# Will this change to a Trainium2 kernel pass its check?

The kernel runs 3 model parts in a row (nomic, lumina, bloom560) on the 8 cores of one Trainium2 chip. It is written with Tile and Bass and kept as a source tree under src/, which a build step joins into one file. The check builds it, runs it in the instruction-level simulator with the race detector on, and compares the outputs with a reference. The source before the change passes.

## The change

~~~diff
--- a/src/common/attention.py
+++ b/src/common/attention.py
@@ -78,8 +78,9 @@
         self.turned = self.free["low", i % 2] = pipe.mark("tensor", last)
     def copy_rows(self, i, b):
         nc, pipe = self.nc, self.pipe
-        pipe.wait("scalar", self.turned)
-        made = pipe.mark("scalar", nc.scalar.copy(b.q[64:65, b.q0 : b.q0 + b.w], self.mix[i % 2][64:65, : b.w]))
+        engine, copy = ("vector", nc.vector.tensor_copy) if self.single else ("scalar", nc.scalar.copy)
+        pipe.wait(engine, self.turned)
+        made = pipe.mark(engine, copy(b.q[64:65, b.q0 : b.q0 + b.w], self.mix[i % 2][64:65, : b.w]))
         self.ready[i] = self.free["mix", i % 2] = made
     def next_st(self):
         slot = self.n_st % 2
@@ -123,7 +124,7 @@
             self.nc.tensor.matmul(self.mix[1][:], self.consts.ident, self.consts.low[:].rearrange("p m n -> p (m n)"), start=True, stop=True)
     def run(self, blocks):
         tiles, self.waiting = self.nk // P, []
-        turn_at = lambda i: tiles // 2 if i else tiles - 3
+        turn_at = lambda i: tiles - 4 if i else tiles - 3
         plan = []
         for i in range(1, len(blocks)):
             units, last = self.score_units(i, blocks[i]), turn_at(i - 1) - 3
@@ -146,6 +147,8 @@
                 self.end(i - 1, blocks[i - 1], (0, 2, 3).index(t))
             if t == turn_at(i) + 1 and i + 1 < len(blocks):
                 self.copy_rows(i + 1, blocks[i + 1])
+            if t in (1, 3):
+                take(g)
             if g + 2 < len(steps):
                 self.scores_t(*steps[g + 2])
             add()
--- a/src/lumina/ahead.py
+++ b/src/lumina/ahead.py
@@ -5,7 +5,7 @@
         self.own_mod, self.fold, self.vecs = own_mod, fold, vecs
         self.tables = tables.Tables(nc, arena, consts, nat, vecs)
     def hooks(self):
-        return {0: self._begin, 8: self._modulate, **self.tables.hooks(9), 17: self._columns, **self.fold.hooks(18)}
+        return {0: self._begin, **self.tables.hooks(4), 11: self._modulate, 17: self._columns, **self.fold.hooks(18)}
     def _begin(self):
         self.own_mod.multiply((0, 1))
         self.own_mod.load()
--- a/src/lumina/qkv.py
+++ b/src/lumina/qkv.py
@@ -3,7 +3,7 @@
 from src.lumina.config import BLOCK, COLS, HALF_CHUNKS, HEADS, TOKENS
 from src.lumina.fold import V
 TILES = ((2, "qk"), (1, "k"), (0, "q"))
-UNITS_BEHIND = {5: 1, 6: 1, 7: 1, 8: 1}
+UNITS_BEHIND = {5: 1, 6: 1, 7: 2}
 class Heads:
     def __init__(self, nc, arena, consts, x, fold, tables):
         self.nc, self.consts, self.x = nc, consts, x
@@ -85,6 +85,8 @@
         self.pv = att.mix[1][:, : 2 * COLS].rearrange("p (t n) -> p t n", t=2)
         att.n_score = 1
         for s in range(n + 3):
+            if 0 <= s - 3 < n:
+                self.place(s - 3)
             if 0 <= s - 1 < n:
                 self.norm(s - 1)
             if s < n:
@@ -93,13 +95,13 @@
                 self.rotate(s - 2)
             if 2 <= s < 2 + TOKENS // P // 2:
                 self.values(2 * (s - 2))
-            if 0 <= s - 3 < n:
-                self.place(s - 3)
-            if 0 <= s - 1 < n:
+            if s == n - 1:
                 self.apply(s - 1)
             att.free["score", 0], att.free["score", 1] = self.at("ln", n - 1), self.at("normed", n - 2)
             for _ in range(UNITS_BEHIND.get(s, 0)):
                 maxima.pop(0)()
+            if 0 <= s - 1 < n and s != n - 1:
+                self.apply(s - 1)
         for i in range(2):
             att.free["st", i] = self.marks["home1", n - 2 + i]
             att.free["prob", i], att.free["inv", i] = self.marks["turned", n - 1], self.marks["normed", n - 1]
--- a/src/nomic/attend.py
+++ b/src/nomic/attend.py
@@ -2,7 +2,6 @@
 from src.common.attention import Attention, Block, halves
 from src.common.kinds import ALU, BF, P
 from src.nomic.config import BLOCK, KEY_CHUNK, MAIN, QUERY_BLOCKS, REST, SCALE, SHARED_BLOCKS, TOKENS
-VALUES_BEHIND = (1, 3, 5)
 def _own_store(send, q0, w):
     n = REST if q0 < 256 else MAIN
     if q0 < 256:
@@ -32,10 +31,11 @@
     pipe.begin()
     with tc.tile_critical(name="n_att", done=pipe.done):
         att.begin()
-        for n, unit in enumerate(att.score_units(0, blocks[0])):
+        values = heads.values(att)
+        for unit in att.score_units(0, blocks[0]):
             unit()
-            if n in VALUES_BEHIND:
-                heads.values(att, VALUES_BEHIND.index(n))
+            next(values)
+        list(values)
         att.run(blocks)
         pipe.close(att.tiles() + [(v, ("tensor", "scalar")), (consts.mask, ("vector",)), *[(x, ("tensor", "vector", "scalar")) for x in q],
                                   *[(x, ("tensor", "vector")) for x in [*k, *twins[0], *twins[1]]],
--- a/src/nomic/qkv.py
+++ b/src/nomic/qkv.py
@@ -36,7 +36,7 @@
         span = slice(n0, n0 + w)
         homes = [x[0:64, span] for x in self.k] if which else [self.q[0][0:64, span], self.both[64:128, span]]
         for h, home in enumerate(homes):
-            (nc.scalar.copy if u % 2 else nc.vector.tensor_copy)(home, ps[64 * h : 64 * h + 64])
+            (nc.vector.tensor_copy if u in (2, 4) else nc.scalar.copy)(home, ps[64 * h : 64 * h + 64])
     def shared_half(self):
         nc, high = self.nc, slice(64, 128)
         for at, lo, hi, n in ((128, 256, 768, 512), (0, 0, 128, 128)):
@@ -44,16 +44,21 @@
             for i, first in enumerate((lo, hi)):
                 nc.tensor.matmul(ps[:], self.pick[high, i, high], self.both[high, first : first + n], start=i == 0, stop=i == 1)
             nc.scalar.copy(self.q[1][0:64, at : at + n], ps[:])
-    def values(self, att, g):
-        nc, pipe, t0, slot = self.nc, att.pipe, 4 * g, g % 2
-        n, ps = min(4, TILES - t0), att.mix[slot][:].rearrange("p (t n) -> p t n", n=P)
-        pipe.wait("tensor", att.free.get(("mix", slot)))
-        for t in range(n):
-            tok = slice((t0 + t) * P, (t0 + t + 1) * P)
-            last = project.accumulate(nc, ps[:, t, :], ((self.xt[:, c, tok], self.sel[2][:, c, :]) for c in range(CHUNKS)))
-        pipe.wait("scalar", pipe.mark("tensor", last))
-        nc.scalar.copy(self.v[:, t0 : t0 + n, 0, 0:64], ps[:, :n, 0:64])
-        att.free["mix", slot] = pipe.mark("scalar", nc.scalar.copy(self.v[:, t0 : t0 + n, 1, 64:128], ps[:, :n, 64:128]))
+    def values(self, att):
+        nc, pipe = self.nc, att.pipe
+        for t0 in range(0, TILES, 4):
+            slot, n = t0 // 4 % 2, min(4, TILES - t0)
+            ps = att.mix[slot][:].rearrange("p (t n) -> p t n", n=P)
+            pipe.wait("tensor", att.free.get(("mix", slot)))
+            for t in range(n):
+                tok = slice((t0 + t) * P, (t0 + t + 1) * P)
+                last = project.accumulate(nc, ps[:, t, :], ((self.xt[:, c, tok], self.sel[2][:, c, :]) for c in range(CHUNKS)))
+                if t < n - 1:
+                    yield
+            pipe.wait("scalar", pipe.mark("tensor", last))
+            nc.scalar.copy(self.v[:, t0 : t0 + n, 0, 0:64], ps[:, :n, 0:64])
+            att.free["mix", slot] = pipe.mark("scalar", nc.scalar.copy(self.v[:, t0 : t0 + n, 1, 64:128], ps[:, :n, 64:128]))
+            yield
     def run(self, tiles, raw, tables):
         nc = self.nc
         project.keep_warm(nc, self.arena, self.consts, "turn", 16, 1)
@@ -66,11 +71,14 @@
             for i in range(2):
                 nc.vector.tensor_scalar(self.pick[:, i, :], self.consts.ident, self.consts.mask[:, i : i + 1], None, ALU.mult)
         units = [(which, n) for which in (0, 1) for n in range(len(SPANS))]
+        project.keep_warm(nc, self.arena, self.consts, "turn", 20, 1)
         select(0)
         base.widen(0)
         self.project(*units[0])
         self.project(*units[1])
         select(1)
+        select(2)
+        pick()
         self.cos = base.turn(0, "tab")
         base.widen(1)
         self.project(*units[2])
@@ -84,9 +92,6 @@
                 self.project(*units[u + 4])
             if u:
                 self.place(u - 1, *units[u - 1])
-            if u == 1:
-                pick()
             if u == 3:
                 self.shared_half()
-                select(2)
 
~~~

## Review

The diff touches the attention pipeline, the lumina hooks and qkv, and the nomic qkv and values. The first question is how src/common/attention.py sets marks and waits before the change.

~~~text
$ cat -n src/common/attention.py | sed -n '1,80p'
1	from typing import Any, Callable, NamedTuple
2	from src.common.kinds import ACT, ALU, AX, BF, EXP_SET, F32, P
3	class Block(NamedTuple):
4	    q: Any
5	    k: Any
6	    v: Callable
7	    q0: int
8	    w: int
9	    top: bool
10	    store: Callable
11	    home: Any = None
12	    twin: Any = None
13	def halves(top):
14	    low, high = slice(0, 64), slice(64, 128)
15	    return (low, high) if top else (high, low)
16	class Attention:
17	    def __init__(self, arena, pipe, consts, tag, nk, chunk, scale, prob1=None):
18	        self.nc, self.pipe, self.consts, self.nk, self.chunk, self.scale = arena.nc, pipe, consts, nk, chunk, scale
19	        self.score = [arena.bank(f"score{i}", [P, 1024]) for i in range(2)]
20	        self.st = [arena.bank(f"st{i}", [P, 512]) for i in range(2)]
21	        self.mix = [arena.bank(f"mix{i}", [P, 512]) for i in range(2)]
22	        self.probs = [arena.tile(f"{tag}_prob{i}", [P, nk // P, 512], BF) for i in range(1 if prob1 else 2)]
23	        self.prob = [[tile[:, t, :] for t in range(nk // P)] for tile in self.probs] + ([prob1] if prob1 else [])
24	        self.inv = [arena.tile(f"{tag}_inv{i}", [P, 512], F32) for i in range(2)]
25	        self.single = nk == chunk
26	        self.neg = None if self.single else arena.tile(tag + "_neg", [P, 2, nk // chunk, 4], F32)
27	        self.low = arena.tile(tag + "_low", [P, 2, 4], BF)
28	        self.maxima, self.ready, self.twinned = {}, {}, {}
29	        self.twins_free = None
30	        self.free = {}
31	        self.n_score = self.n_st = 0
32	        self.stored = {}
33	    def tiles(self):
34	        all3 = ("tensor", "vector", "scalar")
35	        out = [(t, ("tensor", "vector")) for t in self.score] + [(t, ("tensor", "vector", "scalar")) for t in self.probs]
36	        out += [(t, all3) for t in self.st]
37	        out += [(t, all3) for t in self.mix] + [(t, ("vector", "scalar")) for t in self.inv]
38	        out += [] if self.single else [(self.neg, ("vector",))]
39	        return out + [(self.low, ("tensor", "vector")), (self.consts.low, ("tensor",))]
40	    def score_units(self, i, b):
41	        def unit(t, c):
42	            slot = self.n_score % 2
43	            self.n_score += 1
44	            ps = self.score[slot]
45	            self.pipe.wait("tensor", self.free.get(("score", slot)))
46	            rows, half = slice(b.q0 + t * P, b.q0 + (t + 1) * P), self.chunk // 2
47	            both = ps[:].rearrange("p (h n) -> p h n", h=2)[:, :, :half]
48	            split = i > 0
49	            if split:
50	                self.pipe.wait("tensor", self.twinned[id(b.twin)])
51	            for h in range(2):
52	                part, k0 = slice(64 * h, 64 * h + 64) if split else slice(0, P), c * self.chunk + h * half
53	                q, k = (b.twin[0], b.twin[1][part, c * half : (c + 1) * half]) if split and h else (b.q, b.k[part, k0 : k0 + half])
54	                last = self.nc.tensor.matmul(both[:, h], q[part, rows], k, start=True, stop=True)
55	            self.pipe.wait("vector", self.pipe.mark("tensor", last), self.free.get(("low", i % 2)) if self.single else None)
56	            out = self.low[:, i % 2, t : t + 1] if self.single else self.neg[:, i % 2, c, t : t + 1]
57	            best = self.nc.vector.reduce_max(out, both, AX.XY, negate=True)
58	            self.free["score", slot] = self.maxima[i] = self.pipe.mark("vector", best)
59	        return [lambda t=t, c=c: unit(t, c) for c in range(self.nk // self.chunk) for t in range(b.w // P)]
60	    def make_twin(self, b):
61	        half = self.chunk // 2
62	        q, k = (x[64:128, :] for x in b.twin)
63	        src = b.k[0:64, :].rearrange("p (c h n) -> p c h n", h=2, n=half)[:, :, 1]
64	        self.pipe.wait("vector", self.twins_free)
65	        self.nc.vector.tensor_copy(q, b.q[0:64, :])
66	        last = self.nc.vector.tensor_copy(k.rearrange("p (c n) -> p c n", n=half), src)
67	        self.twinned[id(b.twin)] = self.pipe.mark("vector", last)
68	    def rows(self, i, b):
69	        nc, pipe, n, ps = self.nc, self.pipe, b.w // P, self.mix[i % 2]
70	        low, made = self.low[:, i % 2, :n], self.maxima[i]
71	        if not self.single:
72	            neg = self.neg[:, i % 2]
73	            pipe.wait("vector", made, self.free.get(("low", i % 2)))
74	            made = pipe.mark("vector", nc.vector.tensor_tensor(low, neg[:, 0, :n], neg[:, 1, :n], ALU.min))
75	        pipe.wait("tensor", made, self.free.get(("mix", i % 2)))
76	        for t in range(n):
77	            last = nc.tensor.matmul(ps[64:65, t * P : (t + 1) * P], low[:, t : t + 1], self.consts.ident, start=True, stop=True)
78	        self.turned = self.free["low", i % 2] = pipe.mark("tensor", last)
79	    def copy_rows(self, i, b):
80	        nc, pipe = self.nc, self.pipe
~~~

score_units, rows and copy_rows are explicit-wait code; self.turned and free["mix"] are single records. Next question: how run orders rows, copy_rows, scores_t and end, where turn_at and take matter.

~~~text
$ cat -n src/common/attention.py | sed -n '79,158p'
79	    def copy_rows(self, i, b):
80	        nc, pipe = self.nc, self.pipe
81	        pipe.wait("scalar", self.turned)
82	        made = pipe.mark("scalar", nc.scalar.copy(b.q[64:65, b.q0 : b.q0 + b.w], self.mix[i % 2][64:65, : b.w]))
83	        self.ready[i] = self.free["mix", i % 2] = made
84	    def next_st(self):
85	        slot = self.n_st % 2
86	        self.n_st += 1
87	        self.pipe.wait("tensor", self.free.get(("st", slot)))
88	        return slot, self.st[slot]
89	    def scores_t(self, i, b, t):
90	        slot, ps = self.next_st()
91	        self.pipe.wait("tensor", self.ready[i])
92	        one = self.nc.tensor.matmul(ps[:, : b.w], b.k[:, t * P : (t + 1) * P], b.q[:, b.q0 : b.q0 + b.w], start=True, stop=True)
93	        self.waiting.append((slot, self.pipe.mark("tensor", one)))
94	    def step(self, i, b, t, tiles):
95	        nc, pipe, (slot, done) = self.nc, self.pipe, self.waiting.pop(0)
96	        mix, prob = self.mix[i % 2], self.prob[i % 2]
97	        pipe.wait("scalar", done, self.free.get(("prob", i % 2)) if t == 0 else None)
98	        made = pipe.mark("scalar", nc.scalar.activation(prob[t][:, : b.w], self.st[slot][:, : b.w], ACT.Exp, scale=self.scale))
99	        self.free["st", slot] = made
100	        def add():
101	            pipe.wait("tensor", made, self.free.get(("mix", i % 2)) if t == 0 else None)
102	            last = nc.tensor.matmul(mix[:, : b.w], b.v(t), prob[t][:, : b.w], start=t == 0, stop=t == tiles - 1)
103	            if t == tiles - 1:
104	                self.free["prob", i % 2] = pipe.mark("tensor", last)
105	        return add
106	    def end(self, i, b, part):
107	        nc, pipe, (good, sums) = self.nc, self.pipe, halves(b.top)
108	        mix, inv = self.mix[i % 2], self.inv[i % 2]
109	        if part == 0:
110	            pipe.wait("scalar", self.free["prob", i % 2], self.free.get(("inv", i % 2)))
111	            self.inverted = pipe.mark("scalar", nc.scalar.activation(inv[good, : b.w], mix[sums, : b.w], ACT.Ln))
112	        elif part == 1:
113	            pipe.wait("scalar", self.inverted)
114	            self.inverted = pipe.mark("scalar", nc.scalar.activation(inv[good, : b.w], inv[good, : b.w], ACT.Exp, scale=-1.0))
115	        else:
116	            pipe.wait("vector", self.inverted)
117	            last = pipe.mark("vector", b.store(nc.vector, mix[good, : b.w], inv[good, : b.w]))
118	            self.free["mix", i % 2] = self.free["inv", i % 2] = last
119	            self.stored[id(b.home)] = (b.home, last)
120	    def begin(self, warm=0):
121	        self.nc.scalar.preload_act_table_set(EXP_SET)
122	        for _ in range(warm):
123	            self.nc.tensor.matmul(self.mix[1][:], self.consts.ident, self.consts.low[:].rearrange("p m n -> p (m n)"), start=True, stop=True)
124	    def run(self, blocks):
125	        tiles, self.waiting = self.nk // P, []
126	        turn_at = lambda i: tiles // 2 if i else tiles - 3
127	        plan = []
128	        for i in range(1, len(blocks)):
129	            units, last = self.score_units(i, blocks[i]), turn_at(i - 1) - 3
130	            first = tiles if i > 1 else last + 2
131	            plan += [(tiles * (i - 1) + last - (len(units) - 1 - n) * first // len(units), unit) for n, unit in enumerate(units)]
132	            if all(b.twin is not blocks[i].twin for b in blocks[1:i]):
133	                plan.insert(max(0, len(plan) - len(units) - 2), (plan[max(0, len(plan) - len(units) - 2)][0], lambda b=blocks[i]: self.make_twin(b)))
134	        def take(g):
135	            while plan and plan[0][0] <= g:
136	                plan.pop(0)[1]()
137	        self.rows(0, blocks[0])
138	        self.copy_rows(0, blocks[0])
139	        steps = [(i, b, t) for i, b in enumerate(blocks) for t in range(tiles)]
140	        for step in steps[:2]:
141	            self.scores_t(*step)
142	        take(-1)
143	        for g, (i, b, t) in enumerate(steps):
144	            add = self.step(i, b, t, tiles)
145	            if i and t in (0, 2, 3):
146	                self.end(i - 1, blocks[i - 1], (0, 2, 3).index(t))
147	            if t == turn_at(i) + 1 and i + 1 < len(blocks):
148	                self.copy_rows(i + 1, blocks[i + 1])
149	            if g + 2 < len(steps):
150	                self.scores_t(*steps[g + 2])
151	            add()
152	            take(g)
153	            if t == turn_at(i) and i + 1 < len(blocks):
154	                self.rows(i + 1, blocks[i + 1])
155	        for part in range(3):
156	            self.end(i, b, part)
157	def bufs(make, tag, nk, chunk, first, last, probs=2):
158	    out = [make(f"{tag}_prob{i}", nk // P * 1024, first, last) for i in range(probs)]
~~~

Lines 79 to 156 show the loop: rows at turn_at, copy_rows one step later before scores_t two steps ahead. This listing asks which files src/ contains, for the pipe, nomic and lumina modules.

~~~text
$ wc -l src/*
     1 src/NAME
    18 src/banks.py
    83 src/bloom560/attend.py
    25 src/bloom560/cache.py
     6 src/bloom560/config.py
    75 src/bloom560/inputs.py
    53 src/bloom560/mlp.py
    44 src/bloom560/plan.py
   206 src/build.py
    48 src/common/arena.py
   161 src/common/attention.py
    48 src/common/consts.py
    15 src/common/exchange.py
    46 src/common/gather.py
    52 src/common/glu.py
    11 src/common/kinds.py
    62 src/common/norm.py
    11 src/common/partner.py
    26 src/common/pipe.py
    14 src/common/project.py
    40 src/common/rope.py
    49 src/common/stream.py
    14 src/common/transpose.py
    29 src/common/vectors.py
    17 src/lumina/ahead.py
    35 src/lumina/attend.py
    10 src/lumina/config.py
    44 src/lumina/fold.py
    45 src/lumina/mix.py
    25 src/lumina/mlp.py
    64 src/lumina/modulation.py
    18 src/lumina/normed.py
     8 src/lumina/output.py
    47 src/lumina/plan.py
   113 src/lumina/qkv.py
    20 src/lumina/tables.py
    32 src/lumina/weights.py
    17 src/main.py
    45 src/nomic/attend.py
    10 src/nomic/config.py
    37 src/nomic/inputs.py
    42 src/nomic/mix.py
    45 src/nomic/plan.py
    91 src/nomic/qkv.py
    45 src/nomic/rest.py
    22 src/nomic/weights.py
   177 src/schedule.py
  2146 total
~~~

The question now is how the pipe's wait and mark count, and how close and done release tiles.

~~~text
$ cat -n src/common/pipe.py | sed -n '1,26p'
1	ENGINES = ("tensor", "vector", "scalar")
2	class Pipe:
3	    def __init__(self, tc, name):
4	        self.nc = tc.nc
5	        self.sems = {e: tc.alloc_semaphore(f"{name}_{e}") for e in ENGINES}
6	        self.begin()
7	    def begin(self):
8	        self.count = dict.fromkeys(ENGINES, 0)
9	        self.seen = {e: dict.fromkeys(ENGINES, 0) for e in ENGINES}
10	        self.done = {}
11	    def mark(self, engine, inst):
12	        inst.then_inc(self.sems[engine], 1)
13	        self.count[engine] += 1
14	        return engine, self.count[engine]
15	    def wait(self, engine, *marks):
16	        for mark in marks:
17	            if mark is not None and self.seen[engine][mark[0]] < mark[1]:
18	                getattr(self.nc, engine).wait_ge(self.sems[mark[0]], mark[1])
19	                self.seen[engine][mark[0]] = mark[1]
20	    def close(self, tiles, early=()):
21	        for engine in ENGINES:
22	            mine = [tile[:] for tile, engines in tiles if engine in engines]
23	            if self.count[engine]:
24	                self.done[(self.sems[engine], self.count[engine])] = mine
25	        for tile, (engine, count) in early:
26	            self.done.setdefault((self.sems[engine], count), []).append(tile[:])
~~~

The lumina single-chunk branch may use copy_rows on the vector queue. The question is which engines src/lumina/attend.py lists for its tiles at close and what its blocks are.

~~~text
$ cat -n src/lumina/attend.py | sed -n '1,35p'
1	from src.common import exchange
2	from src.common.attention import Attention, Block, halves
3	from src.common.kinds import ALU, BF, P
4	from src.lumina.config import BLOCK, HEADS, QUERY_BLOCKS, SCALE, TOKENS
5	WARM = 14
6	def _store(send, top, q0, w):
7	    good, _ = halves(top)
8	    out = send[good, q0 // BLOCK : (q0 + w) // BLOCK, :]
9	    cut = lambda x: x.rearrange("p (s n) -> p s n", n=BLOCK)
10	    return lambda vector, mix, inv: vector.tensor_tensor(out, cut(mix), cut(inv), ALU.mult)
11	def attend(nc, tc, arena, pipe, consts, heads):
12	    q, k, v = heads.q, heads.k, heads.v
13	    send = [arena.tile(f"l_send{h}", [P if h == 1 else 64, 8, BLOCK], BF) for h in range(HEADS)]
14	    flat = heads.x[:].rearrange("p r c n -> p (r c n)")
15	    att = Attention(arena, pipe, consts, "l", TOKENS, TOKENS, SCALE, [flat[:, 512 * t : 512 * t + 512] for t in range(TOKENS // P)])
16	    kt = arena.tile("l_kt", [P, HEADS, TOKENS // 2], BF)
17	    wf = heads.wf[:].rearrange("p c n -> p (c n)")
18	    twins = [(wf[:, h * TOKENS : (h + 1) * TOKENS], kt[:, h, :]) for h in range(HEADS)]
19	    blocks = [
20	        Block(q[h], k[h], lambda t, h=h: v[:, t, h, :], q0, w, h != 1, _store(send[h], h != 1, q0, w), send[h], twins[h])
21	        for h in (2, 0, 1) for q0, w in QUERY_BLOCKS[h]
22	    ]
23	    pipe.begin()
24	    with tc.tile_critical(name="l_att", done=pipe.done):
25	        att.begin(WARM)
26	        maxima = att.score_units(0, blocks[0])
27	        with nc.named_scope("l_qkv"):
28	            heads.run(att, maxima)
29	        for unit in maxima:
30	            unit()
31	        att.run(blocks)
32	        pipe.close(att.tiles() + heads.tiles() + [(kt, ("tensor", "vector"))], att.stored.values())
33	    recv = [arena.tile(f"l_recv{i}", [P if i == 0 else 64, 8, BLOCK], BF) for i in range(2)]
34	    groups = [[(recv[1][:], send[2][:])], [(recv[0][0:64], send[0][:]), (recv[0][64:128], send[1][64:128])]]
35	    return recv, exchange.all_to_all(tc, groups, "R p S n -> S p R n")
~~~

The order of place, norm, apply and the maxima units changes in src/lumina/qkv.py. The question is which waits and marks each of these stages sets.

~~~text
$ cat -n src/lumina/qkv.py | sed -n '1,80p'
1	from src.common import project
2	from src.common.kinds import ACT, ALU, BF, P
3	from src.lumina.config import BLOCK, COLS, HALF_CHUNKS, HEADS, TOKENS
4	from src.lumina.fold import V
5	TILES = ((2, "qk"), (1, "k"), (0, "q"))
6	UNITS_BEHIND = {5: 1, 6: 1, 7: 1, 8: 1}
7	class Heads:
8	    def __init__(self, nc, arena, consts, x, fold, tables):
9	        self.nc, self.consts, self.x = nc, consts, x
10	        self.tables, self.mats, self.turns = tables.base.tables, tables.mats, tables.tile
11	        self.wf, self.bias, self.bv = fold.out, fold.bias, fold.bv
12	        self.v = arena.tile("l_v", [P, TOKENS // P, HEADS, 128], BF)
13	        for h in range(HEADS):
14	            nc.gpsimd.memset(self.v[:, :, h, 0:64] if h == 1 else self.v[:, :, h, 64:128], 1.0)
15	        self.q, self.k = ([arena.tile(f"l_{key}{h}", [P, TOKENS], BF) for h in range(HEADS)] for key in "qk")
16	        for tile in self.q + self.k:
17	            nc.gpsimd.memset(tile[64:128, :], 0.0)
18	        for tile in self.k:
19	            nc.gpsimd.memset(tile[64:65, :], 1.0)
20	        self.eps = arena.eps[1e-6]
21	        self.homes = {"k": self.k[0:2], "q": self.q[0:2], "qk": (self.q[2], self.k[2])}
22	        self.units = [(at, gain, b) for at, gain in TILES for b in range(2)]
23	        self.marks = {}
24	    def at(self, what, u):
25	        return self.marks.get((what, u))
26	    def project(self, u):
27	        at, _, b = self.units[u]
28	        self.pipe.wait("tensor", self.at("normed", u - 3))
29	        out = self.ps[u % 3].rearrange("p (r n) -> p r n", n=BLOCK)
30	        for c in range(HALF_CHUNKS):
31	            last = self.nc.tensor.matmul(out, self.wf[:, c, 128 * at : 128 * at + 128], self.x[:, 4 * b : 4 * b + 4, c, :],
32	                                         start=c == 0, stop=c == HALF_CHUNKS - 1)
33	        self.pipe.wait("scalar", self.pipe.mark("tensor", last), self.at("ms", u - 2))
34	        one = self.nc.scalar.activation(self.sq[u % 2], self.ps[u % 3], ACT.Square, bias=self.bias[:, at : at + 1])
35	        self.marks["sq", u] = self.pipe.mark("scalar", one)
36	    def values(self, t0):
37	        nc, pipe, v = self.nc, self.pipe, self.v
38	        pipe.wait("tensor", self.at("v", t0 - 2))
39	        for t in range(2):
40	            pairs = [(self.x[:, t0 + t, c, :], self.wf[:, c, V]) for c in range(HALF_CHUNKS)]
41	            last = project.accumulate(nc, self.pv[:, t, :], pairs + [(self.consts.ones_b[0:1, :], self.bv[0:1, :])])
42	        pipe.wait("scalar", pipe.mark("tensor", last))
43	        parts = self.pv.rearrange("p t (h e) -> p t h e", e=64)
44	        nc.scalar.copy(v[:, t0 : t0 + 2, 0:3:2, 0:64], parts[:, :, 0:3:2, :])
45	        self.marks["v", t0] = pipe.mark("scalar", nc.scalar.copy(v[:, t0 : t0 + 2, 1, 64:128], parts[:, :, 1, :]))
46	    def norm(self, u):
47	        nc, pipe, i = self.nc, self.pipe, u % 2
48	        pipe.wait("tensor", self.marks["sq", u], self.at("ln", u - 2))
49	        self.marks["ms", u] = pipe.mark("tensor", nc.tensor.matmul(self.ms[i], self.consts.head_mean, self.sq[i], start=True, stop=True))
50	        pipe.wait("scalar", self.marks["ms", u], self.at("normed", u - 2))
51	        self.marks["ln", u] = pipe.mark("scalar", nc.scalar.activation(self.rms[i], self.ms[i], ACT.Ln, bias=self.eps))
52	        pipe.wait("scalar", self.marks["ln", u])
53	        self.marks["rms", u] = pipe.mark("scalar", nc.scalar.activation(self.rms[i], self.rms[i], ACT.Exp, scale=-0.5))
54	    def apply(self, u):
55	        nc, pipe, i = self.nc, self.pipe, u % 2
56	        pipe.wait("vector", self.marks["rms", u])
57	        at = self.units[u][0]
58	        one = nc.vector.scalar_tensor_tensor(self.nrm[i], self.ps[u % 3], self.bias[:, at : at + 1], self.rms[i], ALU.add, ALU.mult)
59	        self.marks["normed", u] = pipe.mark("vector", one)
60	    def rotate(self, u):
61	        nc, pipe, i = self.nc, self.pipe, u % 2
62	        _, gain, b = self.units[u]
63	        span = slice(512 * b, 512 * b + 512)
64	        pipe.wait("vector", self.marks["normed", u], self.at("turned", u - 2))
65	        for to, table in zip((self.a[i], self.b[i]), self.tables):
66	            one = nc.vector.tensor_tensor(to, self.nrm[i], table[:, span], ALU.mult)
67	        pipe.wait("tensor", pipe.mark("vector", one), self.at("home0", u - 2), self.at("home1", u - 2))
68	        nc.tensor.matmul(self.turn[i], self.mats[gain][0], self.a[i], start=True, stop=False)
69	        one = nc.tensor.matmul(self.turn[i], self.mats[gain][1], self.b[i], start=False, stop=True)
70	        self.marks["turned", u] = pipe.mark("tensor", one)
71	    def place(self, u):
72	        nc, pipe, i = self.nc, self.pipe, u % 2
73	        _, gain, b = self.units[u]
74	        span = slice(512 * b, 512 * b + 512)
75	        for h, (engine, copy) in enumerate((("scalar", nc.scalar.copy), ("vector", nc.vector.tensor_copy))):
76	            pipe.wait(engine, self.marks["turned", u])
77	            one = copy(self.homes[gain][h][0:64, span], self.turn[i][64 * h : 64 * h + 64])
78	            self.marks[f"home{h}", u] = pipe.mark(engine, one)
79	    def run(self, att, maxima):
80	        n, self.pipe = len(self.units), att.pipe
~~~

The remaining lines of src/lumina/qkv.py hold the loop the change rewrites. The question is where each stage stands and what is released after the loop.

~~~text
$ cat -n src/lumina/qkv.py | sed -n '80,113p'
80	        n, self.pipe = len(self.units), att.pipe
81	        self.sq, self.nrm, self.a, self.b = (att.prob[0][2 * i : 2 * i + 2] for i in range(4))
82	        self.rms = [tile[:] for tile in att.inv]
83	        self.ms, self.turn = [att.score[0][:, 512 * i : 512 * i + 512] for i in range(2)], [t[:] for t in att.st]
84	        self.ps = [att.score[1][:, 0:512], att.score[1][:, 512:1024], att.mix[0][:]]
85	        self.pv = att.mix[1][:, : 2 * COLS].rearrange("p (t n) -> p t n", t=2)
86	        att.n_score = 1
87	        for s in range(n + 3):
88	            if 0 <= s - 1 < n:
89	                self.norm(s - 1)
90	            if s < n:
91	                self.project(s)
92	            if 0 <= s - 2 < n:
93	                self.rotate(s - 2)
94	            if 2 <= s < 2 + TOKENS // P // 2:
95	                self.values(2 * (s - 2))
96	            if 0 <= s - 3 < n:
97	                self.place(s - 3)
98	            if 0 <= s - 1 < n:
99	                self.apply(s - 1)
100	            att.free["score", 0], att.free["score", 1] = self.at("ln", n - 1), self.at("normed", n - 2)
101	            for _ in range(UNITS_BEHIND.get(s, 0)):
102	                maxima.pop(0)()
103	        for i in range(2):
104	            att.free["st", i] = self.marks["home1", n - 2 + i]
105	            att.free["prob", i], att.free["inv", i] = self.marks["turned", n - 1], self.marks["normed", n - 1]
106	        att.twins_free = self.marks["home0", n - 1]
107	        att.free["mix", 0], att.free["mix", 1] = self.marks["normed", n - 1], self.marks["v", TOKENS // P - 2]
108	    def tiles(self):
109	        return (
110	            [(t, ("tensor", "vector", "scalar")) for t in [*self.q, *self.k, self.x, self.wf]]
111	            + [(t, ("vector",)) for t in self.tables] + [(t, ("tensor",)) for t in (self.turns, self.bv, self.consts.ones_b)]
112	            + [(self.v, ("tensor", "scalar")), (self.bias, ("scalar", "vector")), (self.consts.eps, ("scalar",))]
113	        )
~~~

Open hazard: in lumina (nk equals chunk) the free record of st is home1 on vector, while home0 on scalar reads the same bank; the scalar ready mark covered it. Closed so far: score slots at s 7, since rotate(5) waits a vector mark after the s 6 maximum. The nomic and lumina sizes decide single and unit counts. The question is what src/nomic/config.py and src/lumina/config.py set, with the constants of the other layers beside them.

~~~text
$ grep -rnE '(QUERY_BLOCKS|SHARED_BLOCKS|KEY_CHUNK|TOKENS|TILES|CHUNKS|MOD_COLS|DIM|HID_TILES|MAIN|REST)\b.* = |Attention\(' src
src/bloom560/config.py:1:TOKENS, DIM, CHUNKS = 16, 1024, 8
src/bloom560/config.py:3:HID_TILES = 4
src/common/glu.py:3:TILES = WIDE // P
src/nomic/config.py:1:TOKENS, DIM, HIDDEN = 1280, 768, 3072
src/nomic/config.py:2:CHUNKS, TILES, HID_TILES = DIM // 128, TOKENS // 128, HIDDEN // 128
src/nomic/config.py:4:MAIN, REST = 128, 32
src/nomic/config.py:7:QUERY_BLOCKS = ((256, 512), (768, 512), (0, 256))
src/nomic/config.py:9:SHARED_BLOCKS = ((128, 512), (0, 128))
src/nomic/config.py:10:KEY_CHUNK = 640
src/nomic/attend.py:27:    att = Attention(arena, pipe, consts, "n", TOKENS, KEY_CHUNK, SCALE)
src/lumina/config.py:1:TOKENS, HALF_DIM, DIM, HIDDEN = 1024, 768, 1536, 4096
src/lumina/config.py:2:CHUNKS, HALF_CHUNKS, TILES = DIM // 128, HALF_DIM // 128, TOKENS // 128
src/lumina/config.py:6:QUERY_BLOCKS = (((0, 512), (512, 512)), ((0, 512), (512, 256), (768, 256)), ((0, 512), (512, 512)))
src/lumina/config.py:9:MOD_COLS = 9
src/lumina/attend.py:15:    att = Attention(arena, pipe, consts, "l", TOKENS, TOKENS, SCALE, [flat[:, 512 * t : 512 * t + 512] for t in range(TOKENS // P)])
src/lumina/qkv.py:5:TILES = ((2, "qk"), (1, "k"), (0, "q"))
~~~

The question is how docs describe the race detector.

~~~text
$ grep -rnE '([Rr]ace|vector clock|happens.before)' docs
(library or docs, not printed)
~~~

The question is whether Tile adds waits inside a critical section.

~~~text
$ grep -rnE tile_critical docs/trainium-docs/programming-models/02-tile.md
(library or docs, not printed)
~~~

The Tile page, line 118, answers the question: Tile adds no waits between instructions of a critical section. The st hazard of lumina should therefore fire on the lines read.

## Verdict

1. src/lumina/attend.py line 15 passes TOKENS twice, so single holds and copy_rows now runs on vector; ready[0] becomes a vector mark.
2. In src/lumina/qkv.py place(4) and place(5) read turn, which is st0 and st1 (line 83), on scalar (home0) and vector (home1). Lines 103-104 record home1 as free["st"].
3. Before, the scalar copy_rows followed home0 on its engine, and scores_t waited for its mark, so the scalar reads were covered.
4. Now tensor meets only vector marks: maxima[0], normed 5, home1, ready[0]. The last scalar mark that vector awaits is rms 5, at s 6; home0 4 and 5 come at s 7 and 8. make_twin waits for home0 5, but take(-1) follows the first two scores_t. Their matmuls overwrite st0 and st1 without order. Tile adds no waits there.
5. Score slots: rotate(5) at s 7 waits for a vector mark after the s 6 maximum; rows(0) waits for the last maximum. Closed.
6. rotate, norm and apply keep their waits after the reorder. Nomic values yields ten times, eight taken behind units and the rest by list; turn_at 6 leaves copy_rows at 7 ahead of the scores_t issued at 8. Closed.

Forecast: data race.

## The check

~~~text
tile_stack_nomic_lumina_bloom560.py: 45 modules, 1996 lines
E   concourse.bass_interp.WorkerRaceCondition: Worker process crashed during simulation: 1 (exit code 1), 2 (exit code 1), 3 (exit code 1), 4 (exit code 1), 5 (exit code 1), 6 (exit code 1), 7 (exit code 1), 8 (exit code 1)
E   Worker 1 raised bass_rust.PsumBankConflict: PSUM bank conflict (core 0): PE WRITE(st0_2926) and the earlier Activation READ(st0_2926) both use PSUM bank 4, partitions 0-31, and nothing orders them: the earlier instruction is Activation instruction #183 and engine PE is only synchronized with Activation instructions through #182. Two engines may not access one 2048-byte PSUM bank within the same 32-partition quadrant at the same time, reads included and whether or not their bytes overlap (here partitions 0-63 on Activation and 0-127 on PE): the bank is one single-ported RAM per partition and the hardware does not arbitrate. On trn2 the NEFF runs to completion and NRT reports TRAINIUM_NC_ERROR_TYPE_PSUM_COLLISION (NRT_EXEC_COMPLETED_WITH_ERR, code 1004), a colliding read can return corrupted data and a colliding Activation or DVE write is mostly dropped; measured for every pairing of a PE write, an Activation read or write and a DVE read or write in one block, clean across quadrants and across banks. Order the two with a semaphore wait, or put them on different banks. (neuron-cc's 
E   Prior Instruction I-3176 : ACT TensorCopy wait:S[DMASW1_88]>=48 out=[dt.bfloat16@l_q0_2549_set:[[1024, 64], [1, 512]]] in=[dt.float32@st0_2926_set:[[512, 64], [1, 512]]]  update:S[att_scalar]++1 layer=timed_kernel/l_att/l_qkv
E   Current Instruction I-3203 :  PE Matmult wait:S[att_vector]>=65 out=[dt.float32@st0_2926_set:[[512, 128], [1, 512]]] in=[dt.bfloat16@l_q2_2551_set:[[1024, 128], [1, 512]], dt.bfloat16@l_k2_2554_set:[[1024, 128], [1, 128]]] start_tensor_calc=True stop_tensor_calc=True tile_size=(128, 128) tile_position=(0, 0)  update:S[att_tensor]++1 layer=timed_kernel/l_att
E   Prior READ AP: PhysicalAccessPattern(ap=[[512, 64], [1, 512]], offset=0, dtype=dt.float32, dynamic_ap_info=None, memref='st0_2926', memsetref='st0_2926_set', shape_register=None, bass_ap=None)
E   Current WRITE AP: PhysicalAccessPattern(ap=[[512, 128], [1, 512]], offset=0, dtype=dt.float32, dynamic_ap_info=None, memref='st0_2926', memsetref='st0_2926_set', shape_register=None, bass_ap=None)
E   Prior Instruction Traceback:
E     File "test_sim_stack_nomic_lumina_bloom560.py", line 1161, in test_tile_stack_nomic_lumina_bloom560
E       _rtest()
E     File "test_sim_stack_nomic_lumina_bloom560.py", line 867, in test_tile_stack_nomic_lumina_bloom560
E       _ret = tile_stack_nomic_lumina_bloom560_kernel(tc, ins, outs)
E     File "src/main.py:17, in tile_stack_nomic_lumina_bloom560_kernel
E       schedule__run(tc, ins, outs)
E     File "src/schedule.py:50, in schedule__run
E       schedule___layers(nc, tc, arena, stream, consts, common_pipe__Pipe(tc, "att"), ins, outs, tiles)
E     File "src/schedule.py:125, in schedule___layers
E       recv, sent = lumina_attend__attend(nc, tc, arena, pipe, consts, heads)
E     File "src/lumina/attend.py:28, in lumina_attend__attend
E       heads.run(att, maxima)
E     File "src/lumina/qkv.py:89, in run
E       self.place(s - 3)
E     File "src/lumina/qkv.py:77, in place
E       one = copy(self.homes[gain][h][0:64, span], self.turn[i][64 * h : 64 * h + 64])
E   Current Instruction Traceback:
E     File "test_sim_stack_nomic_lumina_bloom560.py", line 1161, in test_tile_stack_nomic_lumina_bloom560
E       _rtest()
E     File "test_sim_stack_nomic_lumina_bloom560.py", line 867, in test_tile_stack_nomic_lumina_bloom560
E       _ret = tile_stack_nomic_lumina_bloom560_kernel(tc, ins, outs)
E     File "src/main.py:17, in tile_stack_nomic_lumina_bloom560_kernel
E       schedule__run(tc, ins, outs)
E     File "src/schedule.py:50, in schedule__run
E       schedule___layers(nc, tc, arena, stream, consts, common_pipe__Pipe(tc, "att"), ins, outs, tiles)
E     File "src/schedule.py:125, in schedule___layers
E       recv, sent = lumina_attend__attend(nc, tc, arena, pipe, consts, heads)
E     File "src/lumina/attend.py:31, in lumina_attend__attend
E       att.run(blocks)
E     File "src/common/attention.py:142, in run
E       self.scores_t(*step)
E     File "src/common/attention.py:93, in scores_t
E       one = self.nc.tensor.matmul(ps[:, : b.w], b.k[:, t * common_kinds__P : (t + 1) * common_kinds__P], b.q[:, b.q0 : b.q0 + b.w], start=True, stop=True)
E   (The other workers' errors are in this exception's `raised`, and on stderr.)
1 failed
~~~

## Finding the cause

The check answered: a PSUM bank conflict on st0, with PE synchronized with Activation through #182 while the reader is #183, the l_q0 copy from place at src/lumina/qkv.py line 77. The question is whether one tensor wait for the last home0 removes it.

The message names PSUM bank 4, st0: the Activation copy of place(4) (src/lumina/qkv.py line 77) reads turn[0] into l_q0, and the PE matmul of scores_t (src/common/attention.py line 93, called from line 142) overwrites it with only a wait on att_vector. Each st bank has two readers, home0 on scalar and home1 on vector, but run in src/lumina/qkv.py records only home1 in att.free["st", i]. Before the change copy_rows ran on scalar behind home0, so the wait for ready[0] covered both. The change put copy_rows on vector for single, so PE knows Activation through #182 only and the reader is #183. place(5) on st1 lacks its order in the same way. The mark of home0 for n - 1 follows that of n - 2 on scalar, so one wait covers both.

~~~diff
--- a/src/lumina/qkv.py
+++ b/src/lumina/qkv.py
@@ -106,6 +106,7 @@
             att.free["st", i] = self.marks["home1", n - 2 + i]
             att.free["prob", i], att.free["inv", i] = self.marks["turned", n - 1], self.marks["normed", n - 1]
         att.twins_free = self.marks["home0", n - 1]
+        self.pipe.wait("tensor", att.twins_free)
         att.free["mix", 0], att.free["mix", 1] = self.marks["normed", n - 1], self.marks["v", TOKENS // P - 2]
     def tiles(self):
         return (
~~~

The conflict on st0 and the like one on st1 should be gone, since PE waits for the last home0 mark before the first scores_t. The kernel likely passes; the build had already accepted the order of the lumina hooks, so a cycle of tile slots is not expected.

~~~text
tile_stack_nomic_lumina_bloom560.py: 45 modules, 1997 lines
Relative error of output 0 in the simulator: 3.917e-03
Relative error of output 1 in the simulator: 4.541e-03
Relative error of output 2 in the simulator: 6.202e-03
1 passed
~~~

## Why

In lumina, place in src/lumina/qkv.py reads each of the banks st0 and st1 on scalar (home0) and on vector (home1), but run records only home1 in att.free["st", i]. Before the change, ready[0] came from a scalar copy_rows issued after home0, so the wait for it in scores_t covered the scalar reads. The change moved that copy to vector for single. The check raised PsumBankConflict on st0: PE was synchronized with Activation through #182, and the reader was #183. Adding one tensor wait for the last home0, the rest kept, made the check pass.

In both versions that passed, PE waited, before the first scores_t matmul of lumina, for a scalar mark at or after the last home0; in the failing version it waited for no such mark.

Read before the verdict: src/common/attention.py:1-80, src/common/attention.py:79-158, src/common/pipe.py:1-26, src/lumina/attend.py:1-35, src/lumina/qkv.py:1-80, src/lumina/qkv.py:80-113.
